# Will this change to a Trainium2 kernel pass its check?

The kernel runs 3 model parts in a row (w2v, aftf, olmo1) on the 8 cores of one Trainium2 chip. It is written with Tile and Bass and kept as a source tree under src/, which a build step joins into one file. The check builds it, runs it in the instruction-level simulator with the race detector on, and compares the outputs with a reference. The source before the change passes.

## The change

~~~diff
--- a/src/common/mlp.py
+++ b/src/common/mlp.py
@@ -4,12 +4,12 @@
     n = 8 if 8 * T <= 512 else 4
     return [(r, n) for r in range(0, 8, n)]
 class Banks:
-    def __init__(self, K, s):
-        self.K, self.s, self.i, self.emptied = K, s, 0, []
+    def __init__(self, K, s, pair=3):
+        self.K, self.s, self.pair, self.i, self.emptied = K, s, pair, 0, []
     def take(self, n):
         self.s.pe.wait(*self.emptied[-2:-1] if self.i > 1 else ())
         self.i += 1
-        return self.K.A.bank(6 + (self.i - 1) % 2)[:, 0:n]
+        return self.K.A.bank(2 * self.pair + (self.i - 1) % 2)[:, 0:n]
     def give(self, mark):
         self.emptied.append(mark)
         return mark
@@ -25,7 +25,7 @@
             s.act.wait(s.pe.tick(mm))
             b, out = a[p.vec][:, p.bup + j : p.bup + j + 1], hid[:, j, r0 * T : r0 * T + nr * T]
             s.last(s.pe, h, w)
-            s.last(s.act, hid, a[p.vec], a.pair[3])
+            s.last(s.act, hid, a[p.vec], a.pair[banks.pair])
             banks.give(s.act.tick(nc.scalar.activation(out=out, in_=ps, func=ACTF.Gelu_apprx_tanh, bias=b)))
             yield
 def down(K, s, p, banks, tiles, dve=True):
@@ -43,15 +43,18 @@
             e.wait(s.pe.tick(mm))
             out = a[f"{p.ps}{j // 4}"]
             s.last(s.pe, w, hid)
-            s.last(e, out, a.pair[3])
+            s.last(e, out, a.pair[banks.pair])
             banks.give(e.tick(copy(out[:, r0 : r0 + nr, T * (j % 4) : T * (j % 4) + T], ps.rearrange("p (s t) -> p s t", t=T))))
             yield
-def run(K, p, ups=(), downs=(), loads=(), dve=True):
+def run(K, p, ups=(), downs=(), loads=(), dve=True, pair=3, fill=()):
     a = K.A
     with section(K, f"mlp_{p.hid}_{len(ups)}{len(downs)}") as s:
-        banks = Banks(K, s)
+        banks, fill = Banks(K, s, pair), iter(fill)
         for steps in (up(K, s, p, banks, ups), down(K, s, p, banks, downs, dve)):
             for _ in steps:
                 if banks.i == 1:
                     K.stream.put(K, s, loads, (s.pe, 1))
+                for more in fill:
+                    more(s)
+                    break
 
--- a/src/schedule.py
+++ b/src/schedule.py
@@ -31,7 +31,7 @@
     qkv.zeros(K)
     load_(K, "late_rows", load.late_rows(K) + aftf_load.rows(K))
     K.read_rank()
-    with exchange.round_of(K, 5, "h0_1", "mixA_d", "hA_d", "pA_d0", "pA_d1"):
+    with exchange.round_of(K, 6, "h0_1", "mixA_d", "mixB_d", "hA_d", "pA_d0", "pA_d1"):
         w2v_enter.rows_first(K)
         gather(K, "h0_1", "h0_s")
         both = attend.Attend(K, (w2v.A, w2v.B))
@@ -45,34 +45,32 @@
         project.norm(K, A)
         project.columns(K, A)
         gather(K, "hA_d", "hA_s")
-        attend.steps(K, both, 5, rest)
+        attend.steps(K, both, 7, rest)
         project.bias(K, A)
         tables.load(K, ACTF.Gelu_apprx_tanh)
         olmo1_load.cast(K)
-        mlp.run(K, A, range(4), range(4), dve=False, loads=olmo1_load.gate_up(K, "up_h1") + aftf_load.early(K) + olmo1_load.gate_up(K, "gate_l0"))
+        mlp.run(K, A, range(4), range(4), dve=False, pair=0, fill=attend.rest_of(both, 4), loads=olmo1_load.gate_up(K, "up_h1") + aftf_load.early(K) + olmo1_load.gate_up(K, "gate_l0"))
+        scatter(K, "mixB_d", "mixB_s")
         olmo1_fold.run(K, "up", 0)
         olmo1_fold.run(K, "up", 1)
         scatter(K, "pA_d0", "pA_s0")
         mlp.run(K, A, downs=range(4, 8), dve=False)
         pA = scatter(K, "pA_d1", "pA_s1", later=True)
-        attend.steps(K, both, 6, rest, loads={4: aftf_load.late(K, 0)})
+        project.matmuls(K, B, aftf_load.late(K, 0))
+        project.statistics(K, B)
         pA()
-    with exchange.round_of(K, 6, "mixB_d", "x1_d", "hB_d", "mix2_d", "h2_d0", "h2_d1"):
-        scatter(K, "mixB_d", "mixB_s")
+    with exchange.round_of(K, 5, "x1_d", "hB_d", "mix2_d", "h2_d0", "h2_d1"):
         finish.run(K, A, ("stg2", 0))
         enter.run(K, a["yA"])
         project.columns(K, aftf_groups.ENTER)
         x1 = gather(K, "x1_d", "x1_s", later=True)
-        enter.residual(K, a["yA"])
-        project.matmuls(K, B)
-        near.weigh(K)
-        project.statistics(K, B)
-        near.flip(K)
-        warm.run(K, 6)
         project.norm(K, B)
         project.columns(K, B)
+        gather(K, "hB_d", "hB_s")
+        enter.residual(K, a["yA"])
+        near.weigh(K)
+        near.flip(K)
         x1()
-        gather(K, "hB_d", "hB_s")
         project.bias(K, B)
         mix.run(K, olmo1_load.gate_up(K, "gate_h0"))
         scatter(K, "mix2_d", "mix2_s")
--- a/src/w2v/attend.py
+++ b/src/w2v/attend.py
@@ -114,6 +114,11 @@
         step = nc.vector.tensor_scalar(out=dst, in0=src, scalar1=a["vec1"][:, BV : BV + 1], scalar2=None, op0=ALU.add)
     s.last(s.dve, mixed, a["vec1"], a.pair[2])
     return s.dve.tick(step)
+def rest_of(attend, n):
+    def step(s):
+        attend.into(s)
+        attend.step()
+    return [step] * n
 def steps(K, attend, n, rest=None, kept=FLIPS[:1], head=None, loads={}):
     with section(K, f"attend{attend.i}") as s:
         if head:
--- a/src/w2v/qkv.py
+++ b/src/w2v/qkv.py
@@ -39,7 +39,7 @@
     return cols.rearrange("p (i two) -> p i two", two=2)[:, :, odd]
 class Rest:
     CHUNKS = {2: (2, 1), 3: (2, 1), 4: (2, 1), 5: (2, 1), 8: (1, 1), 9: (1, 0), 12: (0, 1), 13: (0, 1), 14: (0, 1)}
-    WARM = {0: 3, 1: 7, 6: 2, 7: 2, 19: 4, 20: 3, 21: 3, 22: 3, 23: 2}
+    WARM = {0: 3, 1: 7, 6: 2, 7: 2, 15: 4, 16: 3, 17: 2, 18: 2, 19: 1, 20: 2}
     NEEDS = (5, 10, 11, 15)
     def __init__(self, K, loads):
         self.K, self.h0, self.h1, self.marks, self.loads = K, K.A["h0_0"], K.A["h0_1"], [], loads
~~~

## Review

The diff moves four attention steps into the A MLP through fill, with pair=0 for the banks, moves mixB_d into the first exchange round and reorders calls in both rounds. This read asks how src/w2v/attend.py orders the attention steps and which PSUM pairs and tiles they use.

~~~text
$ cat -n src/w2v/attend.py | sed -n '1,80p'
1	from src.common.section import section
2	from src.common.types import ACTF, ALU, AX
3	from src.w2v.config import BLOCK
4	from src.w2v.load import BV
5	def units(g, b):
6	    q0, n = g.spans[b]
7	    return [(g, b, e, q0 + 128 * i, 128 * i) for i in range(n // 128) for e in range(2)] + [(g, b, None, q0 + n - 64, n - 64)]
8	def pieces(g, b):
9	    q, end = g.spans[b][0], sum(g.spans[b])
10	    while q < end:
11	        stop = min(end, (q // 256 + 1) * 256)
12	        yield q - g.spans[b][0], q // 256, q % 256 // 32, (stop - q) // 32
13	        q = stop
14	FLIPS = (4, 6)
15	BREAK = 2
16	class Attend:
17	    def __init__(self, K, groups):
18	        self.K, self.s, self.i = K, None, 0
19	        first, second = ([u for b in range(2) for u in units(g, b)] for g in groups)
20	        self.todo = first + [None] * BREAK + second
21	        self.exps, self.scaled, self.flipped, self.copied, self.mixed = [], [], [], [], []
22	    def into(self, s):
23	        self.s = s
24	    def ends(self, i):
25	        if not 0 <= i < len(self.todo) or not self.todo[i]:
26	            return False
27	        after = self.todo[i + 1] if i + 1 < len(self.todo) else None
28	        return not after or after[:2] != self.todo[i][:2]
29	    def at(self, i):
30	        return self.todo[i] if 0 <= i < len(self.todo) else None
31	    def step(self, rest=None):
32	        K, s, i, n = self.K, self.s, self.i, len(self.todo)
33	        if self.at(i - 4):
34	            self.copied.append(copy(K, s, self.todo[i - 4], i - 4, *self.flipped[i - 4]))
35	        elif 0 <= i - 4 < n:
36	            self.copied.append(self.copied[-1])
37	        if rest:
38	            rest.go(s, i, 0)
39	        if self.at(i):
40	            self.exps.append(weigh(K, s, self.todo[i], i, self.exps[-2:-1], [m for m, _ in self.flipped[i - 4 : i - 3]]))
41	        elif i < n:
42	            self.exps.append(self.exps[-1])
43	        if rest:
44	            rest.go(s, i, 1)
45	        if self.at(i - 3):
46	            self.flipped.append(flip(K, s, i - 3, FLIPS[(i - 3) % 2], self.scaled[i - 3], self.copied[-2:-1]))
47	        elif 0 <= i - 3 < n:
48	            self.flipped.append((self.flipped[-1][0], FLIPS[(i - 3) % 2]))
49	        if rest:
50	            rest.go(s, i, 2)
51	        if self.at(i - 1):
52	            self.scaled.append(scale(K, s, i - 1, self.exps[i - 1]))
53	        elif 0 <= i - 1 < n:
54	            self.scaled.append(self.scaled[-1])
55	        if self.ends(i - 4):
56	            self.mixed.append(mix(K, s, *self.todo[i - 4][:2], self.copied[-2:], self.mixed[-1:]))
57	        self.i += 1
58	def weigh(K, s, unit, i, pair_free, p_free):
59	    nc, a = K.nc, K.A
60	    g, b, e, q0, _ = unit
61	    q, pair, p, att = a["q" + g.name], a.pair[i % 2], a[f"p{i % 4}"], a["att1"]
62	    st = att[:, i, :]
63	    s.pe.wait(*pair_free)
64	    for half in range(2):
65	        c = BLOCK * b + 320 * half
66	        for e1 in (0, 1) if e is None else (e,):
67	            rows, kT = slice(64 * e1, 64 * e1 + 64), a[f"kT{e1}"]
68	            out, cols = (pair[rows, half, 0:320], slice(q0, q0 + 64)) if e is None else (pair[:, half, 0:320], slice(q0, q0 + 128))
69	            step = nc.tensor.matmul(out, lhsT=q[:, cols], rhs=kT[:, c : c + 320], start=True, stop=True)
70	    s.dve.wait(s.pe.tick(step))
71	    top = s.dve.tick(nc.vector.tensor_reduce(out=st[:, 0:1], in_=pair[:, :, 0:320], axis=AX.XY, op=ALU.max, negate=True))
72	    s.act.wait(top, *p_free)
73	    out = p[:, :].rearrange("p (h c) -> p h c", h=2)
74	    s.last(s.pe, q, a["kT0"], a["kT1"])
75	    s.last(s.act, pair, att, p)
76	    return s.act.tick(nc.scalar.activation(out=out, in_=pair[:, :, 0:320], func=ACTF.Exp, bias=st[:, 0:1], scale=1.0, accum_out=st[:, 1:2]))
77	def scale(K, s, i, ready):
78	    nc, p, att = K.nc, K.A[f"p{i % 4}"], K.A["att1"]
79	    st = att[:, i, :]
80	    s.dve.wait(ready)
~~~

The diff adds rest_of beside steps in src/w2v/attend.py. This read asks what steps does around each step (sections, heads, rest, kept) that rest_of leaves out.

~~~text
$ cat -n src/w2v/attend.py | sed -n '81,150p'
81	    s.dve.wait(s.dve.tick(nc.vector.reciprocal(st[:, 2:3], st[:, 1:2])))
82	    s.last(s.dve, p, att)
83	    return s.dve.tick(nc.vector.tensor_scalar(out=p[:, :], in0=p[:, :], scalar1=st[:, 2:3], scalar2=None, op0=ALU.mult))
84	def flip(K, s, i, bank, ready, bank_free):
85	    nc, p, ps = K.nc, K.A[f"p{i % 4}"], K.A.half(bank)
86	    s.pe.wait(ready, *bank_free)
87	    for r in range(5):
88	        step = nc.tensor.transpose(ps[:, 128 * r : 128 * r + 128], p[:, 128 * r : 128 * r + 128], K.A["ident"][:, :])
89	    s.last(s.pe, p, K.A["ident"], K.A.pair[bank // 2])
90	    return s.pe.tick(step), bank
91	def copy(K, s, unit, i, ready, bank):
92	    nc, a = K.nc, K.A
93	    _, b, e, _, c = unit
94	    cols = a.half(bank)[:, 0:640].rearrange("p (r t) -> p r t", r=5)
95	    clock, put = (s.dve, nc.vector.tensor_copy) if i % 4 == 3 else (s.act, nc.scalar.copy)
96	    clock.wait(ready)
97	    for e1 in (0, 1) if e is None else (e,):
98	        pT, n = a[f"pT{2 * b + e1}"], 64 if e is None else 128
99	        step = put(pT[:, :, c : c + n], cols[:, :, 64 * e1 : 64 * e1 + 64] if e is None else cols)
100	        s.last(clock, pT, a.pair[bank // 2])
101	    return clock.tick(step)
102	def mix(K, s, g, b, ready, bank_free):
103	    nc, a, n = K.nc, K.A, g.spans[b][1]
104	    out, mixed = a.bank(5)[:, 0:n], a[f"mix{g.name}_s"]
105	    s.pe.wait(*ready, *bank_free)
106	    for r in range(5):
107	        for e in range(2):
108	            rows, pT = slice(64 * e, 64 * e + 64), a[f"pT{2 * b + e}"]
109	            step = nc.tensor.matmul(out[rows, :], lhsT=a["v"][:, 5 * b + r, rows], rhs=pT[:, r, 0:n], start=r == 0, stop=r == 4)
110	            s.last(s.pe, pT, a["v"])
111	    s.dve.wait(s.pe.tick(step))
112	    for c, h, s0, ns in pieces(g, b):
113	        dst, src = mixed[:, s0 : s0 + ns, 32 * h : 32 * h + 32], out[:, c : c + 32 * ns].rearrange("p (s i) -> p s i", i=32)
114	        step = nc.vector.tensor_scalar(out=dst, in0=src, scalar1=a["vec1"][:, BV : BV + 1], scalar2=None, op0=ALU.add)
115	    s.last(s.dve, mixed, a["vec1"], a.pair[2])
116	    return s.dve.tick(step)
117	def steps(K, attend, n, rest=None, kept=FLIPS[:1], head=None, loads={}):
118	    with section(K, f"attend{attend.i}") as s:
119	        if head:
120	            head(s)
121	        attend.into(s)
122	        for i in range(n):
123	            attend.step(rest)
124	            if i in loads:
125	                K.stream.put(K, s, loads[i], (s.pe, s.pe.n))
126	    assert len(attend.copied) == len(attend.flipped) or attend.flipped[-1][1] in kept, "the transposes of a paused unit would be lost"
~~~

The diff reorders calls in src/schedule.py. This read asks for the order of sections before the change, with the calls in both exchange rounds.

~~~text
$ cat -n src/schedule.py | sed -n '1,80p'
1	from src.aftf import enter, mix, near
2	from src.aftf import groups as aftf_groups
3	from src.aftf import load as aftf_load
4	from src.aftf import plan as aftf_plan
5	from src.common import arena, consts, exchange, finish, mlp, project, stores, tables, warm
6	from src.common.context import Kernel
7	from src.common.types import ACTF
8	from src.olmo1 import down, gateup
9	from src.olmo1 import enter as olmo1_enter
10	from src.olmo1 import fold as olmo1_fold
11	from src.olmo1 import load as olmo1_load
12	from src.olmo1 import plan as olmo1_plan
13	from src.w2v import attend, load, qkv
14	from src.w2v import enter as w2v_enter
15	from src.w2v import config as w2v
16	from src.w2v import plan as w2v_plan
17	from src.w2v.groups import GROUP
18	PLAN = {**consts.PLAN, **w2v_plan.PLAN, **aftf_plan.PLAN, **olmo1_plan.PLAN}
19	def run(tc, ins, outs):
20	    nc = tc.nc
21	    with nc.sbuf_tensor("arena", [128, arena.SIZE // 4], arena.F32) as slab:
22	        K = Kernel(tc, ins, outs, arena.Arena(nc, slab, PLAN))
23	        with tc.manual_schedule():
24	            stages(K)
25	def stages(K):
26	    a, load_ = K.A, K.stream.issue
27	    A, B, (C, D), P = GROUP["A"], GROUP["B"], aftf_groups.STRIPES, aftf_groups.PROJECT
28	    load_(K, "first", load.first(K))
29	    load.entered(K)
30	    consts.make(K)
31	    qkv.zeros(K)
32	    load_(K, "late_rows", load.late_rows(K) + aftf_load.rows(K))
33	    K.read_rank()
34	    with exchange.round_of(K, 5, "h0_1", "mixA_d", "hA_d", "pA_d0", "pA_d1"):
35	        w2v_enter.rows_first(K)
36	        gather(K, "h0_1", "h0_s")
37	        both = attend.Attend(K, (w2v.A, w2v.B))
38	        rest = qkv.Rest(K, load.project(K) + load.kept(K) + load.up(K) + load.down(K) + load.after(K) + aftf_load.positions(K) + aftf_load.after(K) + olmo1_load.vectors(K))
39	        attend.steps(K, both, 12, rest, head=lambda s: w2v_enter.tiles(K, s))
40	        scatter(K, "mixA_d", "mixA_s")
41	        attend.steps(K, both, 3, rest, kept=attend.FLIPS, loads={0: olmo1_load.gate_up(K, "up_l0", "up_h0", "up_l1")})
42	        project.matmuls(K, A)
43	        project.statistics(K, A)
44	        aftf_load.columns(K)
45	        project.norm(K, A)
46	        project.columns(K, A)
47	        gather(K, "hA_d", "hA_s")
48	        attend.steps(K, both, 5, rest)
49	        project.bias(K, A)
50	        tables.load(K, ACTF.Gelu_apprx_tanh)
51	        olmo1_load.cast(K)
52	        mlp.run(K, A, range(4), range(4), dve=False, loads=olmo1_load.gate_up(K, "up_h1") + aftf_load.early(K) + olmo1_load.gate_up(K, "gate_l0"))
53	        olmo1_fold.run(K, "up", 0)
54	        olmo1_fold.run(K, "up", 1)
55	        scatter(K, "pA_d0", "pA_s0")
56	        mlp.run(K, A, downs=range(4, 8), dve=False)
57	        pA = scatter(K, "pA_d1", "pA_s1", later=True)
58	        attend.steps(K, both, 6, rest, loads={4: aftf_load.late(K, 0)})
59	        pA()
60	    with exchange.round_of(K, 6, "mixB_d", "x1_d", "hB_d", "mix2_d", "h2_d0", "h2_d1"):
61	        scatter(K, "mixB_d", "mixB_s")
62	        finish.run(K, A, ("stg2", 0))
63	        enter.run(K, a["yA"])
64	        project.columns(K, aftf_groups.ENTER)
65	        x1 = gather(K, "x1_d", "x1_s", later=True)
66	        enter.residual(K, a["yA"])
67	        project.matmuls(K, B)
68	        near.weigh(K)
69	        project.statistics(K, B)
70	        near.flip(K)
71	        warm.run(K, 6)
72	        project.norm(K, B)
73	        project.columns(K, B)
74	        x1()
75	        gather(K, "hB_d", "hB_s")
76	        project.bias(K, B)
77	        mix.run(K, olmo1_load.gate_up(K, "gate_h0"))
78	        scatter(K, "mix2_d", "mix2_s")
79	        olmo1_fold.run(K, "gate", 0)
80	        tables.load(K, ACTF.Gelu_apprx_tanh)
~~~

The lines show weigh on pair[i % 2], flips on banks 4 and 6, mix on bank 5, and the diff shows the first two chunks of src/common/mlp.py taking banks without any wait. The schedule now has 12, 3, 7 and 4 attention steps where it had 12, 3, 5 and 6. This read asks how a section opens, what s.last guards, and how a mark from an older section is waited for, so that a resumed step can be checked.

~~~text
$ cat -n src/common/section.py | sed -n '1,40p'
1	from contextlib import contextmanager
2	ENGINES = ("tensor", "scalar", "vector", "gpsimd")
3	def whole(t):
4	    return t[tuple(slice(None) for _ in t.shape)]
5	class Clock:
6	    def __init__(self, section, engine, sem):
7	        self.section, self.engine, self.sem, self.n, self.seen = section, engine, sem, 0, {}
8	    def tick(self, step):
9	        step.then_inc(self.sem, 1)
10	        self.n += 1
11	        return self, self.n
12	    def wait(self, *marks):
13	        for clock, n in marks:
14	            if clock.section is self.section and self.seen.get(clock, 0) < n:
15	                self.seen[clock] = n
16	                self.engine.wait_ge(clock.sem, n)
17	class Section:
18	    def __init__(self, nc, sems, done):
19	        self.done, self.at_end, self.loads = done, {}, {}
20	        self.sp = Clock(self, nc.sync, None)
21	        self.clocks = [Clock(self, getattr(nc, e), sem) for e, sem in zip(ENGINES, sems)]
22	        self.pe, self.act, self.dve, self.pool = self.clocks
23	    def free(self, mark, *tensors):
24	        self.done.setdefault((mark[0].sem, mark[1]), []).extend(map(whole, tensors))
25	    def last(self, clock, *tensors):
26	        for t in tensors:
27	            self.at_end[clock, t.name] = t
28	    def close(self):
29	        for (clock, _), t in self.at_end.items():
30	            self.free((clock, clock.n), t)
31	        for c in self.clocks:
32	            if c.n:
33	                self.done.setdefault((c.sem, c.n), [])
34	@contextmanager
35	def section(K, name):
36	    done = {}
37	    with K.nc.named_scope(name), K.tc.tile_critical(name=name, done=done):
38	        s = Section(K.nc, K.sems, done)
39	        yield s
40	        s.close()
~~~

The diff moves mixB_d from the second round to the first and swaps the numbers 5 and 6 given to round_of. This read asks what the number and the names in round_of decide, and what scatter and gather wait on.

~~~text
$ cat -n src/common/exchange.py | sed -n '1,40p'
1	from contextlib import contextmanager
2	from concourse import mybir
3	from concourse.replica_groups import get_cc_xor_peer_info
4	from src.common.section import whole
5	from src.common.types import CORES, GROUPS
6	@contextmanager
7	def round_of(K, transfers, *filled):
8	    outs = [whole(K.A[n]) for n in filled]
9	    with K.tc.collective(replica_groups=GROUPS, shared_outs=outs, sems=transfers) as cc:
10	        K.round = (cc, iter(cc.sems))
11	        yield
12	        assert next(K.round[1], None) is None, "the round has transfers left"
13	def send(K, dst, src, later, **how):
14	    cc, sems = K.round
15	    arrived = next(sems)
16	    with K.nc.named_scope("send_" + src.tensor.name):
17	        inc = cc.remote_dma_broadcast_einops(dst, src, remote_sem=arrived, **how)
18	        if later:
19	            return lambda: cc.wait_inc(arrived, inc, acquire=[dst], block_collective=True)
20	        cc.wait_inc(arrived, inc, acquire=[dst])
21	def gather(K, dst, src, later=False):
22	    flat = src if len(src.shape) == 2 else src.rearrange("p k t -> p (k t)")
23	    return send(K, dst, flat, later, repeat="R p c -> S p R c")
24	def scatter(K, dst, src, later=False):
25	    return send(K, dst, src, later, rearrange="R p S c -> S p R c")
26	def to_root(K, dst, parts, queue):
27	    cc, sems = K.round
28	    arrived = next(sems)
29	    for place, src in parts(0):
30	        queue.dma_start(out=place, in_=src)
31	    for arm in K.tc.SwitchCoreId([mybir.EngineType.Pool], n=128):
32	        rank = arm.logical % CORES
33	        if rank:
34	            peer = get_cc_xor_peer_info(arm.logical, rank)
35	            for place, src in parts(rank):
36	                cc.remote_dma(place, src, remote_sem=arrived, pid=peer.peer_pid, routing_id=peer.peer_routing_id, dma_engine_mask=peer.peer_dma_mask)
37	        else:
38	            masks = [get_cc_xor_peer_info(arm.logical + r, r).peer_dma_mask for r in range(1, CORES)]
39	            cc.wait_entry_barrier(synchronizes=[whole(dst)])
40	            cc.wait_inc(arrived, len(parts(0)) * sum(m.bit_count() for m in masks), acquire=[whole(dst)])
~~~

B's mixing, projection and late loads change their order, so the lifetimes of tiles may now overlap. This read asks where the w2v plan places mixB, hB, p, pT, hidden and h tiles and until when each lives.

~~~text
$ cat -n src/w2v/plan.py | sed -n '1,57p'
1	from src.common.types import BF16, F32
2	KB = 1024
3	PLAN = {
4	    **{f"xt{t}": ((46 + 2 * t) * KB, (128, 1024), BF16, 0, 0) for t in range(5)},
5	    "xe1": (56 * KB, (80, 1024), BF16, 0, 0),
6	    "sq": (147 * KB + 512, (128, 4, 1024), BF16, 0, 0),
7	    "h0_s": (58 * KB, (128, 8, 80), BF16, 0, 1),
8	    "h0_0": (0, (128, 8, 640), BF16, 0, 2),
9	    "h0_1": (10 * KB, (128, 8, 640), BF16, 0, 2),
10	    "wq1": (121 * KB, (128, 8, 128), BF16, 0, 2),
11	    "wk1": (123 * KB, (128, 8, 128), BF16, 0, 2),
12	    "wv1": (125 * KB, (128, 8, 128), BF16, 0, 2),
13	    "vT": (190 * KB, (128, 640), BF16, 1, 2),
14	    "qA": (135 * KB, (128, 512), BF16, 0, 6),
15	    "qB": (136 * KB, (128, 768), BF16, 0, 6),
16	    "kT0": (137 * KB + 512, (128, 1280), BF16, 0, 6),
17	    "kT1": (156 * KB + 256, (128, 1280), BF16, 0, 7),
18	    "v": (140 * KB, (128, 10, 128), BF16, 0, 6),
19	    "p0": (142 * KB + 512, (128, 640), BF16, 2, 6),
20	    "p1": (142 * KB + 1792, (128, 640), BF16, 2, 6),
21	    "p2": (142 * KB + 3072, (128, 640), BF16, 2, 6),
22	    "p3": (142 * KB + 4352, (128, 640), BF16, 2, 6),
23	    **{f"pT{i}": ((181 * KB, 147 * KB + 512)[i // 2] + 4480 * (i % 2), (128, 5, 448), BF16, 2, 6) for i in range(4)},
24	    "wo1": (70 * KB, (128, 8, 1024), BF16, 0, 7),
25	    "wup1": (86 * KB, (128, 8, 512), BF16, 0, 9),
26	    "wdn1": (94 * KB, (128, 4, 1024), BF16, 0, 11),
27	    "xA": (102 * KB, (64, 1024), F32, 0, 8),
28	    "xB": (106 * KB, (96, 1024), F32, 0, 13),
29	    "xAb": (110 * KB, (64, 1024), BF16, 0, 5),
30	    "xBb": (195 * KB, (96, 1024), BF16, 0, 9),
31	    "mixA_s": (114 * KB, (128, 8, 64), BF16, 2, 4),
32	    "mixA_d": (115 * KB, (128, 8, 64), BF16, 0, 4),
33	    "mixB_s": (116 * KB, (128, 8, 96), BF16, 3, 7),
34	    "mixB_d": (117 * KB + 512, (128, 8, 96), BF16, 0, 7),
35	    "hA_s": (121 * KB, (128, 8, 64), BF16, 4, 6),
36	    "hB_s": (122 * KB, (128, 8, 96), BF16, 7, 9),
37	    "hA_d": (127 * KB, (128, 8, 512), BF16, 0, 6),
38	    "hB_d": (143 * KB, (128, 8, 768), BF16, 7, 9),
39	    "hidA": (159 * KB, (128, 4, 512), BF16, 6, 6),
40	    "hidB": (159 * KB, (128, 4, 768), BF16, 9, 11),
41	    **{f"pA_s{h}": (165 * KB + 4096 * h, (128, 8, 256), BF16, 6, 7) for h in range(2)},
42	    **{f"pA_d{h}": (173 * KB + 4096 * h, (128, 8, 256), BF16, 0, 8) for h in range(2)},
43	    **{f"pB_s{h}": (181 * KB + 6144 * h, (128, 8, 384), BF16, 12, 13) for h in range(2)},
44	    **{f"pB_d{h}": (143 * KB + 6144 * h, (128, 8, 384), BF16, 11, 13) for h in range(2)},
45	    "yA": (193 * KB, (64, 1024), BF16, 8, 10),
46	    "yB": (195 * KB, (96, 1024), BF16, 13, 14),
47	    "rows0": (22 * KB, (1, 2304), BF16, 0, 0),
48	    "rows1": (27 * KB, (1, 2688), BF16, 0, 1),
49	    "vec0": (198 * KB + 576, (128, 18), F32, 0, 2),
50	    "vec1": (197 * KB, (128, 40), F32, 0, 13),
51	    "bo1": (66 * KB, (1, 1024), BF16, 0, 7),
52	    "bd1": (68 * KB, (96, 1024), BF16, 0, 13),
53	    "st1": (62 * KB + 512, (128, 6, 16), F32, 0, 1),
54	    "stg1": (197 * KB + 768, (128, 2, 16), F32, 4, 13),
55	    "att1": (63 * KB, (128, 22, 4), F32, 2, 6),
56	    "zg": (64 * KB, (96, 1024), BF16, 4, 7),
57	}
~~~

The aftf late load now goes in at project.matmuls of B rather than at an attention step. This read asks where the aftf plan places its tiles.

~~~text
$ cat -n src/aftf/plan.py | sed -n '1,39p'
1	from src.common.types import BF16, F32
2	KB = 1024
3	PLAN = {
4	    "pos": (42 * KB, (128, 4, 512), BF16, 2, 9),
5	    "nearT": (156 * KB + 256, (128, 1280), BF16, 8, 10),
6	    "wq2": (22 * KB, (128, 8, 128), BF16, 6, 10),
7	    "wk2": (24 * KB, (128, 8, 128), BF16, 6, 10),
8	    "wv2": (20 * KB, (128, 8, 128), BF16, 6, 10),
9	    "wup2": (26 * KB, (128, 8, 512), BF16, 12, 14),
10	    "wdn2": (34 * KB, (128, 4, 1024), BF16, 12, 14),
11	    "wo2a": (165 * KB, (128, 4, 1024), BF16, 8, 12),
12	    "wo2b": (173 * KB, (128, 4, 1024), BF16, 9, 12),
13	    "x1_s": (123 * KB + 512, (128, 8, 64), BF16, 8, 10),
14	    "x1_d": (135 * KB, (128, 8, 512), BF16, 7, 10),
15	    "heT": (62 * KB, (128, 512), BF16, 10, 10),
16	    "hvT": (63 * KB, (128, 512), BF16, 10, 10),
17	    "sig": (64 * KB, (128, 512), BF16, 10, 10),
18	    "heN": (65 * KB, (128, 4, 128), BF16, 10, 10),
19	    "hvN": (66 * KB, (128, 4, 128), BF16, 10, 10),
20	    "rden": (114 * KB, (128, 512), F32, 10, 10),
21	    "mix2_s": (119 * KB, (128, 8, 64), BF16, 10, 12),
22	    "mix2_d": (120 * KB, (128, 8, 64), BF16, 10, 12),
23	    "xC": (110 * KB, (64, 1024), F32, 8, 15),
24	    "zg2": (205 * KB, (64, 1024), BF16, 8, 15),
25	    **{f"h2_s{h}": (124 * KB + 512 + 512 * h, (128, 8, 32), BF16, 12, 14) for h in range(2)},
26	    **{f"h2_d{h}": ((127 + 4 * h) * KB, (128, 8, 256), BF16, 10, 14) for h in range(2)},
27	    **{f"hid2_{h}": ((155 + 2 * h) * KB, (128, 4, 256), BF16, 14, 14) for h in range(2)},
28	    **{f"p2_{h}_s{j}": ((165 + 8 * h + 2 * j) * KB, (128, 8, 128), BF16, 14, 15) for h in range(2) for j in range(2)},
29	    **{f"p2_{h}_d{j}": ((169 + 8 * h + 2 * j) * KB, (128, 8, 128), BF16, 13, 15) for h in range(2) for j in range(2)},
30	    "y2": (42 * KB, (64, 1024), BF16, 15, 17),
31	    "bo2": (199 * KB, (64, 1024), BF16, 2, 8),
32	    "bd2": (201 * KB, (64, 1024), BF16, 2, 15),
33	    "vec2": (197 * KB + 160, (128, 40), F32, 0, 15),
34	    "rows20": (159 * KB, (1, 2432), BF16, 0, 5),
35	    "rows21": (165 * KB, (1, 2560), BF16, 0, 5),
36	    "stg2": (197 * KB + 512, (128, 3, 16), F32, 4, 15),
37	    "negmax": (198 * KB + 512, (128, 8), F32, 0, 10),
38	    "bkrow": (198 * KB + 128, (1, 128), BF16, 0, 10),
39	}
~~~

hB_d and x1_d share arena ranges with attention tiles. The hazards are bank or pair clashes, the mixB_d and x1_d barriers, the wo2 late load over pA_s, and semaphore counts. Unit counts depend on the span values. This read asks which spans the w2v config sets, to see whether steps 22 to 25 still call weigh on pair 0.

~~~text
$ cat -n src/w2v/config.py | sed -n '1,22p'
1	from dataclasses import dataclass
2	from concourse import bass
3	D, HEADS, HD, HID = 1024, 16, 64, 4096
4	BLOCK, BLOCKS, TOKENS = 640, 2, 1280
5	EPS = 1e-5
6	@dataclass(frozen=True)
7	class Group:
8	    name: str
9	    stripes: tuple
10	    spans: tuple
11	    @property
12	    def tokens(self):
13	        return 256 * len(self.stripes)
14	    @property
15	    def mine(self):
16	        return 32 * len(self.stripes)
17	A = Group("A", ((1, 2), (513, 2)), ((0, 320), (320, 192)))
18	B = Group("B", ((0, 2), (512, 2), (1024, 1)), ((0, 320), (320, 448)))
19	def rows(ap, first, step, start, n):
20	    if step == 1:
21	        return ap[bass.ds(start + first, n), :]
22	    return ap.rearrange("(n two) d -> n two d", two=2)[bass.ds(start + first // 2, n), first % 2, :]
~~~

Spans give 8, 2 blank and 12 units, 22 in all, so steps 22 to 25 call weigh for none and leave pair 0 to the MLP. The late load of aftf now starts in project.matmuls of B. This read asks which tiles late, early and after fill, so their bytes can be compared with pA_s0 at 165 KB and the attention tiles.

~~~text
$ cat -n src/aftf/load.py | sed -n '1,32p'
1	from src.aftf.config import BA, BK, BM, BQ, BUP, BV, GA, GM
2	from src.common import vectors
3	from src.common.section import section
4	from src.common.stream import blocked, folded
5	ROWS = ({"g_a": 0, "b_a": 1024, "b_q": 2048, "b_k": 2176, "b_v": 2304}, {"g_m": 0, "b_m": 1024, "b_mup": 2048})
6	COLUMNS = (((GA, 0, 8, 8), (BA, 1024, 8, 8), (BQ, 2048, 1, 1), (BK, 2176, 1, 1), (BV, 2304, 1, 1)), ((GM, 0, 8, 8), (BM, 1024, 8, 8), (BUP, 2048, 1, 4)))
7	def rows(K):
8	    return [vectors.row(K, f"rows2{i}", "aftf_" + n, c) for i in range(2) for n, c in ROWS[i].items()]
9	def columns(K):
10	    nc, a = K.nc, K.A
11	    with section(K, "vectors_aftf") as s:
12	        ps, c = a.bank(5)[:, 0:39], ROWS[0]["b_k"]
13	        for i in range(2):
14	            step = vectors.flip(K, ps, a[f"rows2{i}"], COLUMNS[i])
15	        s.dve.wait(s.pe.tick(step))
16	        nc.vector.tensor_copy(a["bkrow"][:, :], a["rows20"][:, c : c + 128])
17	        s.dve.tick(nc.vector.tensor_copy(a["vec2"][:, 0:39], ps))
18	        s.last(s.pe, a["rows20"], a["rows21"], a["ones"])
19	        s.last(s.dve, a["rows20"], a["bkrow"], a["vec2"], a.pair[2])
20	def after(K):
21	    return [(K.A[n], K.A[n][:, :], K.ins["aftf_" + src][:].unsqueeze(0).broadcast_to([64, 1024])) for n, src in (("bo2", "b_o"), ("bd2", "b_mdown"))]
22	def positions(K):
23	    return [blocked(K, "pos", "aftf_pos")]
24	def early(K):
25	    return [folded(K, f"w{n}2", "aftf_w_" + n) for n in "kvq"]
26	def up(K):
27	    return [folded(K, "wup2", "aftf_w_mup")]
28	def down(K):
29	    return [blocked(K, "wdn2", "aftf_w_mdown")]
30	def late(K, half):
31	    t, src = K.A["wo2" + "ab"[half]], K.ins["aftf_w_o"][512 * half : 512 * half + 512, :].rearrange("(k p) n -> p k n", p=128)
32	    return [(t, t[:, :, :], src)]
~~~

Sections rest on tile_critical with done, and rounds on collective with shared_outs and sems. This search asks where in the libraries these are described.

~~~text
$ grep -rnE 'def tile_critical|def collective|shared_outs|def wait_inc|wait_entry_barrier|block_collective|def manual_schedule' lib/concourse
(library or docs, not printed)
~~~

Still open is wo2a at 165 KB under the in-flight pA_s1. This read asks how a send source is released.

~~~text
$ cat -n lib/concourse/tile.py | sed -n '600,679p'
(library or docs, not printed)
~~~

This read asks what block_collective holds, for the new order of the hB_d gather before x1().

~~~text
$ cat -n lib/concourse/tile.py | sed -n '680,759p'
(library or docs, not printed)
~~~

tile.py lines 633 to 636 say that Tile gives a send without local_sem one of its own completion semaphores, and lines 746 to 749 that a blocking wait holds back the same collective's later sends on the Pool queue. Neither turns x1() after the hB_d gather into a cycle. The entry rule of tile_critical, on which copy(18) and scale(21) rest since their marks are skipped, stays open. Does the changed kernel pass the check?

## Verdict

1. The change puts attention steps 22-25 into A's first MLP on pair 0, sends mixB_d and projects B in the first round, and gathers hB_d before x1().
2. Banks: spans give 22 units (8+2+12), so weigh, the user of pairs 0 and 1, ends at step 21. Steps 22-25 use banks 4, 6 and 5; the MLP uses 0 and 1.
3. Pause: step 21 runs flip(18) in bank 4, which kept allows. Copy(18) and scale(21) carry marks of a closed section, which Clock.wait skips; they rest on section entry through done (att1, p and pair marks in attend.py). The entry rule was not read: open, likely sound.
4. Inside the section flip(21) waits for copy(19) on DVE, and mix waits for copies 20 and 21 on ACT, so PE has the order on pT2 and pT3.
5. Sends: the first round has 6 names and 6 transfers. x1() waits for sends that precede it, so no cycle follows from its place behind hB_d.
6. Bytes: x1_d (135-143 KB) and hB_d (143-155 KB) cover q, kT0, v, p, pT2 and most of pT3, whose last uses in the attention steps precede that round, as before. wo2a (165 KB) covers pA_s1 while its send may run, as before; without local_sem Tile tracks the read. Its overlap rule was not read: the heaviest open risk, likely closed.
7. Outcome: passes.

Forecast: passes.

## The check

~~~text
tile_stack_w2v_aftf_olmo1.py: 39 modules, 1458 lines
Relative error of output 0 in the simulator: 3.680e-03
Relative error of output 1 in the simulator: 4.888e-03
Relative error of output 2 in the simulator: 5.939e-03
1 passed
~~~

## What the pass rests on

The changed kernel passed, with relative errors of 3.680e-03, 4.888e-03 and 5.939e-03. The interleaving rests on the MLP using pair 0 while flips use banks 4 and 6. Does the kernel fail in the race detector when the MLP keeps pair 3, so that bank 6 has two users in one section?

pair=0 in src/schedule.py keeps the MLP's banks (0 and 1) away from bank 6, which flip(19) and flip(21) write in the same section. Banks.take waits for the MLP's own readers of its banks, and flip for its scale and for an earlier copy; neither waits for the other's readers. With the default pair=3 the first up chunk lies in bank 6, and flip(19) in step 22 overwrites it on PE; its marks, scaled[19] and copied[17], belong to a closed section and are skipped, and nothing orders it behind the Gelu on ACT that reads the chunk.

~~~diff
--- a/src/schedule.py
+++ b/src/schedule.py
@@ -49,7 +49,7 @@
         project.bias(K, A)
         tables.load(K, ACTF.Gelu_apprx_tanh)
         olmo1_load.cast(K)
-        mlp.run(K, A, range(4), range(4), dve=False, pair=0, fill=attend.rest_of(both, 4), loads=olmo1_load.gate_up(K, "up_h1") + aftf_load.early(K) + olmo1_load.gate_up(K, "gate_l0"))
+        mlp.run(K, A, range(4), range(4), dve=False, fill=attend.rest_of(both, 4), loads=olmo1_load.gate_up(K, "up_h1") + aftf_load.early(K) + olmo1_load.gate_up(K, "gate_l0"))
         scatter(K, "mixB_d", "mixB_s")
         olmo1_fold.run(K, "up", 0)
         olmo1_fold.run(K, "up", 1)
~~~

The race detector should report a PsumBankConflict in section mlp_hidA_44 on pair3: a transpose of flip(19) on PE writes bank 6 against the Gelu activation on ACT that reads the first up chunk.

~~~text
tile_stack_w2v_aftf_olmo1.py: 39 modules, 1458 lines
E   concourse.bass_interp.WorkerRaceCondition: Worker process crashed during simulation: 3 (exit code 1), 6 (exit code 1), 7 (exit code 1)
E   Worker 3 raised bass_rust.PsumBankConflict: PSUM bank conflict (core 2): Activation READ(pair3) and the earlier PE WRITE(pair3) both use PSUM bank 6, partitions 0-31, and nothing orders them: the earlier instruction is PE instruction #531 and engine Activation is only synchronized with PE instructions through #526. Two engines may not access one 2048-byte PSUM bank within the same 32-partition quadrant at the same time, reads included and whether or not their bytes overlap (here partitions 0-127 on PE and 0-127 on Activation): the bank is one single-ported RAM per partition and the hardware does not arbitrate. On trn2 the NEFF runs to completion and NRT reports TRAINIUM_NC_ERROR_TYPE_PSUM_COLLISION (NRT_EXEC_COMPLETED_WITH_ERR, code 1004), a colliding read can return corrupted data and a colliding Activation or DVE write is mostly dropped; measured for every pairing of a PE write, an Activation read or write and a DVE read or write in one block, clean across quadrants and across banks. Order the two with a semaphore wait, or put them on different banks. (neuron-cc's scheduler fen
E   Prior Instruction I-1438 :  PE Matmult out=[dt.bfloat16@pair3_set+512:[[2048, 128], [1, 128]]] in=[dt.bfloat16@timed_kernel/ident_94_set:[[128, 128], [1, 128]], dt.bfloat16@timed_kernel/p3_121_set+512:[[640, 128], [1, 128]]] start_tensor_calc=True stop_tensor_calc=True is_transpose=True tile_size=(128, 128) tile_position=(0, 0)  update:S[steps_tensor]++1 layer=timed_kernel/mlp_hidA_44
E   Current Instruction I-1417 : ACT Activation wait:S[load0]>=64 out=[dt.bfloat16@timed_kernel/hidA_141_set:[[2048, 128], [1, 512]]] in=[dt.float32@pair3_set:[[1024, 128], [1, 512]], dt.float32@timed_kernel/vec1_156_set+17:[[40, 128], [1, 1]], 1, 0] func=ActivationFunctionType.Gelu_apprx_tanh  update:S[steps_scalar]++1 layer=timed_kernel/mlp_hidA_44
E   Prior WRITE AP: PhysicalAccessPattern(ap=[[2048, 128], [1, 128]], offset=512, dtype=dt.bfloat16, dynamic_ap_info=None, memref='pair3', memsetref='pair3_set', shape_register=None, bass_ap=None)
E   Current READ AP: PhysicalAccessPattern(ap=[[1024, 128], [1, 512]], offset=0, dtype=dt.float32, dynamic_ap_info=None, memref='pair3', memsetref='pair3_set', shape_register=None, bass_ap=None)
E   Prior Instruction Traceback:
E     File "test_sim_stack_w2v_aftf_olmo1.py", line 1161, in test_tile_stack_w2v_aftf_olmo1
E       _rtest()
E     File "test_sim_stack_w2v_aftf_olmo1.py", line 867, in test_tile_stack_w2v_aftf_olmo1
E       _ret = tile_stack_w2v_aftf_olmo1_kernel(tc, ins, outs)
E     File "src/main.py:6, in tile_stack_w2v_aftf_olmo1_kernel
E       schedule__run(tc, ins, outs)
E     File "src/schedule.py:24, in schedule__run
E       schedule__stages(K)
E     File "src/schedule.py:52, in schedule__stages
E       common_mlp__run(K, A, range(4), range(4), dve=False, fill=w2v_attend__rest_of(both, 4), loads=olmo1_load__gate_up(K, "up_h1") + aftf_load__early(K) + olmo1_load__gate_up(K, "gate_l0"))
E     File "src/common/mlp.py:58, in common_mlp__run
E       more(s)
E     File "src/w2v/attend.py:120, in step
E       attend.step()
E     File "src/w2v/attend.py:46, in step
E       self.flipped.append(w2v_attend__flip(K, s, i - 3, w2v_attend__FLIPS[(i - 3) % 2], self.scaled[i - 3], self.copied[-2:-1]))
E     File "src/w2v/attend.py:88, in w2v_attend__flip
E       step = nc.tensor.transpose(ps[:, 128 * r : 128 * r + 128], p[:, 128 * r : 128 * r + 128], K.A["ident"][:, :])
E   Current Instruction Traceback:
E     File "test_sim_stack_w2v_aftf_olmo1.py", line 1161, in test_tile_stack_w2v_aftf_olmo1
E       _rtest()
E     File "test_sim_stack_w2v_aftf_olmo1.py", line 867, in test_tile_stack_w2v_aftf_olmo1
E       _ret = tile_stack_w2v_aftf_olmo1_kernel(tc, ins, outs)
E     File "src/main.py:6, in tile_stack_w2v_aftf_olmo1_kernel
E       schedule__run(tc, ins, outs)
E     File "src/schedule.py:24, in schedule__run
E       schedule__stages(K)
E     File "src/schedule.py:52, in schedule__stages
E       common_mlp__run(K, A, range(4), range(4), dve=False, fill=w2v_attend__rest_of(both, 4), loads=olmo1_load__gate_up(K, "up_h1") + aftf_load__early(K) + olmo1_load__gate_up(K, "gate_l0"))
E     File "src/common/mlp.py:54, in common_mlp__run
E       for _ in steps:
E     File "src/common/mlp.py:29, in common_mlp__up
E       banks.give(s.act.tick(nc.scalar.activation(out=out, in_=ps, func=common_types__ACTF.Gelu_apprx_tanh, bias=b)))
E   (The other workers' errors are in this exception's `raised`, and on stderr.)
1 failed
~~~

## Why

In the changed kernel, four attention steps run inside A's first MLP section, mlp_hidA_44. There `pair=0` in src/schedule.py puts the MLP chunks in banks 0 and 1, while flip in src/w2v/attend.py writes banks 4 and 6. The try without `pair=0` failed with PsumBankConflict: flip(19) on PE wrote bank 6 of pair3, and nothing ordered it with the Gelu on ACT that reads the first up chunk. The runs do not isolate the new exchange order, the wo2a load or the pause at bank 4.

In these runs, MLP chunks and attention transposes held in separate sections, or in one section on separate banks, and failed when they shared bank 6 in one section with nothing ordering the transpose and the Gelu.

Read before the verdict: src/w2v/attend.py:1-80, src/w2v/attend.py:81-150, src/schedule.py:1-80, src/common/section.py:1-40, src/common/exchange.py:1-40, src/w2v/plan.py:1-57, src/aftf/plan.py:1-39, src/w2v/config.py:1-22, src/aftf/load.py:1-32, lib/concourse/tile.py:600-679, lib/concourse/tile.py:680-759.
